# Will this change to a Trainium2 kernel pass its check?

The kernel runs 3 model parts in a row (gemma1b, dsv2, olmo1) on the 8 cores of one Trainium2 chip. It is written with Tile and Bass and kept as a source tree under src/, which a build step joins into one file. The check builds it, runs it in the instruction-level simulator with the race detector on, and compares the outputs with a reference. The source before the change passes.

## The change

~~~diff
--- a/src/common/stream.py
+++ b/src/common/stream.py
@@ -5,13 +5,19 @@
     def __init__(self, k, depth=16):
         self.k, self.depth, self.count = k, depth, 0
         self.ring = [k.tc.alloc_semaphore(f"stream{i}") for i in range(depth)]
-    def load(self, out, in_, after=(), run=None):
+        self.issued = []
+    def load(self, out, in_, after=(), run=None, ahead=None):
         sp = self.k.sp
         sp.wait(after)
         turn, slot = divmod(self.count, self.depth)
         self.count += 1
         if turn:
             sp.wait(Mark(self.ring[slot], 16 * turn))
+        if ahead:
+            sp.wait(self.issued[-ahead])
         sp.eng.dma_start(out=out, in_=in_, **({"max_dma_last_dim": run} if run else {})).then_inc(self.ring[slot], 16)
-        return Mark(self.ring[slot], 16 * (turn + 1))
+        self.issued.append(Mark(self.ring[slot], 16 * (turn + 1)))
+        return self.issued[-1]
+    def pieces(self, pairs, after=(), run=None, ahead=None):
+        return [self.load(out, in_, after, run, ahead) for out, in_ in pairs]
 
--- a/src/dsv2/inputs.py
+++ b/src/dsv2/inputs.py
@@ -2,7 +2,7 @@
 from src.common.consts import Batch
 from src.common.kit import BF
 from src.common.stream import tiles
-from src.dsv2.config import FF, HIDDEN, PARTS
+from src.dsv2.config import FF, HIDDEN
 def load_small(k):
     batch = Batch(k, k.pool, "dsv2_small")
     for name in ("cos", "sin"):
@@ -12,20 +12,24 @@
     kv, raw = tiles(k.ins["dsv2_w_kv"], 0, 16), k.sb["d_wkv_raw"]
     k.m["d_wkv_raw"] = [k.stream.load(raw[:, :, 0:128], kv[:, :, bass.ds((k.sp_pid // 2) * 128, 128)], after),
                         k.stream.load(raw[:, :, 128:192], kv[:, :, 512:576])]
-def load_tiles(k, name, k0, k1, after=()):
+def load_tiles(k, name, k0, k1, after=(), step=16, ahead=None):
     out = {"w_q": "d_wq_raw", "w_lift": "d_lift", "w_o": "d_wo"}[name]
-    k.m.setdefault(("loaded", out), []).append(k.stream.load(k.sb[out][:, k0:k1, :], tiles(k.ins[f"dsv2_{name}"], k0, k1), after))
-def load_up(k, name, part, half, after=()):
-    (h0, n), k0 = PARTS[part], 8 * half
-    out = k.sb[f"d_{name}"][:, FF * k0 : FF * (k0 + 8)].rearrange("p (k c) -> p k c", c=FF)[:, :, h0 : h0 + n]
-    k.m.setdefault((f"d_{name}", part), []).append(k.stream.load(out, tiles(k.ins[f"dsv2_w_{name}"], k0, k0 + 8)[:, :, h0 : h0 + n], after))
+    pairs = [(k.sb[out][:, i : min(i + step, k1), :], tiles(k.ins[f"dsv2_{name}"], i, min(i + step, k1))) for i in range(k0, k1, step)]
+    k.m["loaded", out] = k.stream.pieces(pairs, after, ahead=ahead)
+def load_up(k, name, after=(), ahead=None):
+    out = k.sb[f"d_{name}"][:, 0 : 16 * FF].rearrange("p (k c) -> p k c", c=FF)
+    src = tiles(k.ins[f"dsv2_w_{name}"], 0, 16)
+    k.m[f"d_{name}"] = k.stream.pieces([(out[:, i, :], src[:, i, :]) for i in range(16)], after, ahead=ahead)
 def zero_down(k):
     for rows in (slice(32, 64), slice(64, 128)):
         k.pool.wait(k.pool.last)
         k.m["d_down zeros"] = k.pool.done(k.nc.gpsimd.memset(k.sb["d_down"][rows, 5, :], 0.0))
-def load_down(k, hidden, after):
-    for j in hidden:
+def load_down(k, ahead=None):
+    k.m["d_down"] = []
+    for j in range(6):
         rows = 128 if j < 5 else HIDDEN[5][1]
-        src = k.ins["dsv2_w_down"][128 * j : 128 * j + rows, :]
-        k.m.setdefault("d_down", []).append(k.stream.load(k.sb["d_down"][0:rows, j, :], src, [after, k.m["folded"], k.m["d_down zeros"], k.m["d_prob", 1, 1]], run=1024))
+        for cols in (slice(0, 1024), slice(1024, 2048)):
+            out, src = k.sb["d_down"][0:rows, j, cols], k.ins["dsv2_w_down"][128 * j : 128 * j + rows, cols]
+            after = [k.m["folded"], k.m["d_down zeros"], k.m["d_prob", 1, 1] if j == 4 else None]
+            k.m["d_down"].append(k.stream.load(out, src, after, run=1024, ahead=ahead))
 
--- a/src/dsv2/mlp.py
+++ b/src/dsv2/mlp.py
@@ -8,7 +8,7 @@
     k.m["d_zeros"] = k.pool.done(k.nc.gpsimd.memset(k.sb["d_a"][:, FF : FF + PAD], 0.0))
 def up(k, g, part, which, k0=0, k1=16):
     sb, w, bank, (h0, n) = k.sb, ("d_gate", "d_up")[which], BANKS[part][which], PARTS[part]
-    k.pe.wait(k.m[w, part], k.m["xg", g], k.banks.free[bank] if k0 == 0 else None)
+    k.pe.wait(k.m[w], k.m["xg", g], k.banks.free[bank] if k0 == 0 else None)
     for kt in range(k0, k1):
         t = mm(k, k.banks.acc(bank, 128, n), sb[f"xg{g}"][:, kt // 2, 128 * (kt % 2) : 128 * (kt % 2) + 128],
                sb[w][:, FF * kt + h0 : FF * kt + h0 + n], kt == 0, kt == 15, mark=kt == k1 - 1)
--- a/src/gemma1b/inputs.py
+++ b/src/gemma1b/inputs.py
@@ -35,10 +35,10 @@
     k.m["x48"] = [k.stream.load(x48[16 * g : 16 * g + 16, :], x[bass.ds(k.sp_pid * 16 + 128 * g, 16), :]) for g in range(GROUPS)]
 def load_out(k):
     k.m["w_o"] = k.stream.load(k.sb["w_o"][:], tiles(k.ins["gemma1b_w_o"], 0, 2))
-def load_up(k, name, part, k0, k1, after=()):
+def load_up(k, name, part, k0, k1, after=(), ahead=None):
     c0, c1 = PARTS[part]
     out = k.sb[name][:, FF * k0 : FF * k1].rearrange("p (k c) -> p k c", c=FF)[:, :, c0:c1]
-    k.m.setdefault((name, part), []).append(k.stream.load(out, tiles(k.ins[f"gemma1b_{name}"], k0, k1)[:, :, c0:c1], after))
+    k.m.setdefault((name, part), []).append(k.stream.load(out, tiles(k.ins[f"gemma1b_{name}"], k0, k1)[:, :, c0:c1], after, ahead=ahead))
 def load_down(k, k0, k1, after=()):
     down, n, full = k.ins["gemma1b_w_down"], HIDDEN[-1][1], min(k1, 6)
     if k0 < full:
--- a/src/olmo1/inputs.py
+++ b/src/olmo1/inputs.py
@@ -1,16 +1,17 @@
 from src.common.stream import tiles
 def _slots(cache, first, count):
     return cache[first // 2 : (first + count) // 2].rearrange("b h s e -> s (b h) e")
-def load_keys(k, n, after=()):
+def load_keys(k, n, after=(), ahead=None):
     rows = k.ins["olmo1_k_past"][16 * n : 16 * n + 16].rearrange("b h s e -> (b h s) e").rearrange("(g p i) e -> p g (i e)", p=128, i=8)
     out = k.sb["o_kT"][:, 32 * n : 32 * n + 32, :].rearrange("p (g i) e -> p g (i e)", g=4)
-    k.m["keys", n] = k.stream.load(out, rows, after)
-def load_projection(k, i, after):
+    k.m["keys", n] = k.stream.pieces([(out[:, g, :], rows[:, g, :]) for g in range(4)], after, run=1024, ahead=ahead)
+def load_projection(k, i, after, ahead=None):
     w = k.ins[f"olmo1_w_{'qkv'[i]}"]
-    k.m["o_w", i] = [k.stream.load(k.sb["o_w"][:, i, k0 : k0 + 8], tiles(w, k0, k0 + 8), after) for k0 in (0, 8)]
-def load_values(k, part, after=()):
+    k.m["o_w", i] = k.stream.pieces([(k.sb["o_w"][:, i, k0 : k0 + 4], tiles(w, k0, k0 + 4)) for k0 in range(0, 16, 4)], after, ahead=ahead)
+def load_values(k, part, after=(), ahead=None):
     out = k.sb["o_v0"][:, 16 * part : 16 * part + 16, :] if part < 4 else k.sb[f"o_v{part - 3}"][:]
-    k.m["o_v", part] = k.stream.load(out, _slots(k.ins["olmo1_v_past"], 16 * part, 16), after)
+    src = _slots(k.ins["olmo1_v_past"], 16 * part, 16)
+    k.m["o_v", part] = k.stream.pieces([(out[:, i : i + 8, :], src[:, i : i + 8, :]) for i in (0, 8)], after, ahead=ahead)
 def load_wo(k, after):
     k.m["o_wo"] = k.stream.load(k.sb["o_wo"][:], tiles(k.ins["olmo1_w_o"], 0, 16), after)
 
--- a/src/olmo1/project.py
+++ b/src/olmo1/project.py
@@ -28,7 +28,7 @@
     k.pe.wait(k.banks.free[bank], k.m["eps"])
     mm(k, k.banks.acc(bank, 128, 288), k.sb["ones"][:], k.sb["zero"][:].to_broadcast([128, 288]), True, False)
     for piece in (0, 1):
-        k.pe.wait(k.m["o_cg"][piece], [k.m["o_w", i][piece] for i in range(3)])
+        k.pe.wait(k.m["o_cg"][piece], [k.m["o_w", i][2 * piece : 2 * piece + 2] for i in range(3)])
         for part in range(6):
             for j in range(8 * piece, 8 * piece + 8):
                 t = mm(k, out[:, part, :], k.sb["o_w"][:, part // 2, j, 128 * (part % 2) : 128 * (part % 2) + 128], k.sb["o_cg"][:, j, :],
--- a/src/phases/attention.py
+++ b/src/phases/attention.py
@@ -119,6 +119,8 @@
     first_queries(k)
     inputs.load_up(k, "w_up", 0, 6, 9, k.m["w parts", 0].ready)
     inputs.load_up(k, "w_gate", 1, 0, 9)
+    for k0 in (0, 3, 6):
+        inputs.load_up(k, "w_up", 1, k0, k0 + 3, ahead=2)
     second_queries(k)
     residual(k)
     act_tables.use(k, "gelu")
--- a/src/phases/dsv2.py
+++ b/src/phases/dsv2.py
@@ -3,21 +3,10 @@
 from src.gemma1b import finish
 from src.gemma1b import mlp as g_mlp
 from src.phases.mlp import late, late_gelu
-def stream_before(k):
-    inputs.load_up(k, "gate", 0, 0, [k.m["y", 0].ready, k.m["x1", 2], k.m["y_attn", 1]])
-    inputs.load_up(k, "gate", 0, 1, k.m["y", 1].ready)
-def stream_behind(k, sent):
-    if sent == "kvT":
-        inputs.load_tiles(k, "w_o", 0, 16, [k.m["kvT", 0].read, k.m["w parts", 1].read])
-        inputs.load_up(k, "up", 0, 0)
-    elif sent == "d_mix":
-        inputs.load_up(k, "up", 0, 1, k.m["d_mix", 0].read)
-        inputs.load_up(k, "gate", 1, 0)
-    else:
-        inputs.load_up(k, "gate", 1, 1, k.m["xg", 0].read)
-        for half in (0, 1):
-            inputs.load_up(k, "up", 1, half)
-        inputs.load_down(k, range(6), ())
+def stream_for_mlp(k):
+    inputs.load_up(k, "gate", [k.m["y", 0].ready, k.m["x1", 2], k.m["y_attn", 1], k.m["w parts", 1].read], 4)
+    inputs.load_tiles(k, "w_o", 0, 16, step=2, ahead=4)
+    inputs.load_up(k, "up", ahead=4)
 def projections(k, g, banks):
     project.rotary(k, g, banks[0])
     for part, bank in zip((2, 0), banks[1:]):
@@ -35,7 +24,6 @@
     projections(k, 0, banks)
     project.query(k, 0, 1, banks[3])
     take_projections(k, 0, banks, (4, 5))
-    stream_behind(k, "kvT")
     late(k, 5)
     late(k, 6)
     lift.latent_squares(k, 0)
@@ -58,7 +46,6 @@
     project.query(k, 1, 1, banks[3])
     for h in (0, 1):
         attend.mix(k, 0, h, h)
-    stream_behind(k, "d_mix")
     take_projections(k, 1, banks, (7, 2))
     for g in (0, 1):
         finish.spread_rows(k, g)
@@ -80,7 +67,7 @@
         attend.scores(k, 1, h, h)
     attend.exps(k, 1, (0, 1))
     attend.probs(k, 1)
-    stream_behind(k, "xg")
+    inputs.load_down(k, 4)
     g_mlp.down_part(k, 2, 0, 3, False)
     for h, bank in ((0, 4), (1, 5)):
         attend.turn_probs(k, 1, h, bank)
@@ -93,7 +80,7 @@
     finish.turn_all_rows(k, 0, (6, 7))
     finish.turn_all_rows(k, 1, (6, 7))
 def dsv2_attention(k):
-    stream_before(k)
+    stream_for_mlp(k)
     first_half(k)
     second_half(k)
 
--- a/src/phases/last.py
+++ b/src/phases/last.py
@@ -10,7 +10,7 @@
     mlp.up(k, 0, 0, 1)
     mlp.hidden(k, 0, 0)
     for n in range(3):
-        inputs.load_keys(k, n, k.m["up done", 2])
+        inputs.load_keys(k, n, k.m["up done", 2], 4)
     out.w_o(k, 1, 4)
     out.take(k, 1, 4)
     mlp.up(k, 0, 1, 0, 0, 8)
@@ -34,16 +34,16 @@
     mlp.send_first(k)
 def stream_for_olmo1(k):
     for i in range(3):
-        inputs.load_projection(k, i, [k.m["rows", "y0_0"], k.m["rows", "y0_1"], k.m["down 1", 2], k.m["seeded", 1]])
+        inputs.load_projection(k, i, [k.m["rows", "y0_0"], k.m["rows", "y0_1"], k.m["down 1", 2], k.m["seeded", 1]], 4)
     for part in (0, 1):
-        inputs.load_values(k, part, [k.m["query", 1, 1], k.m["kn", 1, 1], k.m["d_v", 1]])
+        inputs.load_values(k, part, [k.m["query", 1, 1], k.m["kn", 1, 1], k.m["d_v", 1]], 4)
     for part in (2, 3):
-        inputs.load_values(k, part, k.m["d_out", 1])
+        inputs.load_values(k, part, k.m["d_out", 1], 4)
 def second_group(k):
     project.prepare(k)
     finish.turn_rows(k, 2, (6, 7))
     for part in (4, 5):
-        inputs.load_values(k, part, k.m["y0 read"])
+        inputs.load_values(k, part, k.m["y0 read"], 4)
     inputs.load_wo(k, k.m["d_mix", 1].read)
     out.scales(k, 1)
     mlp.up(k, 1, 0, 0)
--- a/src/phases/mlp.py
+++ b/src/phases/mlp.py
@@ -5,8 +5,7 @@
 from src.gemma1b import attend, finish, inputs, mlp, out
 UP = ((0, 2), (1, 3))
 def stream_for_dsv2(k):
-    inputs.load_up(k, "w_up", 1, 0, 9, k.m["hT", 0])
-    d_inputs.load_kv(k)
+    d_inputs.load_kv(k, k.m["hT", 0].read)
     d_inputs.load_tiles(k, "w_lift", 0, 4)
     inputs.load_down(k, 0, 3)
     inputs.load_down(k, 3, 7)
~~~

## Review

The change moves many weight loads of src/phases/dsv2.py and src/phases/mlp.py earlier and adds an ahead wait in src/common/stream.py. Which files does src/ hold, so that memory placement and semaphores can be found?

~~~text
$ wc -l src/*
     1 src/NAME
   206 src/build.py
     3 src/common/act_tables.py
    41 src/common/arena.py
    10 src/common/banks.py
    99 src/common/consts.py
    28 src/common/exchange.py
    19 src/common/finished.py
    35 src/common/kit.py
    29 src/common/lanes.py
    38 src/common/norms.py
    28 src/common/ops.py
    32 src/common/softmax.py
    16 src/common/stream.py
     7 src/common/warm.py
    35 src/dsv2/attend.py
     8 src/dsv2/config.py
    44 src/dsv2/fold.py
    30 src/dsv2/inputs.py
    37 src/dsv2/lift.py
    83 src/dsv2/mlp.py
    47 src/dsv2/out.py
    33 src/dsv2/plan.py
    57 src/dsv2/project.py
    40 src/gemma1b/attend.py
    10 src/gemma1b/config.py
    61 src/gemma1b/finish.py
    67 src/gemma1b/inputs.py
    61 src/gemma1b/mlp.py
    95 src/gemma1b/out.py
    33 src/gemma1b/plan.py
    65 src/gemma1b/qkv.py
    20 src/gemma1b/tables.py
    73 src/gemma1b/turn_x.py
    37 src/main.py
    59 src/olmo1/attend.py
     4 src/olmo1/config.py
    15 src/olmo1/inputs.py
    11 src/olmo1/keys.py
    11 src/olmo1/out.py
    16 src/olmo1/plan.py
    55 src/olmo1/project.py
   124 src/phases/attention.py
    98 src/phases/dsv2.py
     4 src/phases/keys.py
    90 src/phases/last.py
    67 src/phases/mlp.py
    12 src/schedule.py
  2094 total
~~~

The listing names three plan.py files. Which tensors does src/dsv2/plan.py place, and at which offsets?

~~~text
$ cat -n src/dsv2/plan.py | sed -n '1,33p'
1	from src.common.kit import BF, F32
2	from src.dsv2.config import EACH, FF, GROUPS, PAD
3	def place(k):
4	    row = k.sb.row
5	    row("C", 0, ("d_wq", [128, 9, 384], BF), ("d_wkv", [128, 9, 192], BF), ("d_lift", [128, 4, 512], BF), ("d_wo", [128, 16, 256], BF),
6	        ("d_down", [128, 6, 2048], BF))
7	    at = row("C", 24704, ("d_wq_raw", [128, 16, 384], BF), ("d_wkv_raw", [128, 16, 192], BF))
8	    assert at <= k.sb.at["d_down"] + 5 * 4096
9	    row("A", 0, ("d_gate", [128, 16 * FF], BF), ("d_up", [128, 16 * FF], BF))
10	    at = row("D", 43712, *((f"yr{h}", [128, 8, 11, 16], BF) for h in (0, 1)),
11	             *((f"kvT{h}", [128, 512], BF) for h in (0, 1)), *((f"kv_src{h}", [128, 64], BF) for h in (0, 1)),
12	             *((f"k_raw{h}", [128, 128], BF) for h in (0, 1)))
13	    at = row("D", at, ("qn", [128, 2, 256], BF), ("q_raw", [128, 256], BF), ("q_rot", [128, 256], BF), ("d_t1", [128, 128], F32),
14	        ("d_t2", [128, 128], F32), ("d_cosT", [128, 256], BF), ("d_sinT", [128, 256], BF), ("d_mix_src", [128, 2, 128], BF),
15	        ("k_rot", [128, 256], BF), ("kn", [128, 2, 256], BF), ("fold", [128, 384], F32))
16	    assert k.sb.at["fold"] == 58304 and at <= 60096
17	    row("D", 56768, ("fold2", [128, 384], F32))
18	    row("D", 60096, ("x2", [128, 2, 256], F32))
19	    row("D", 0, ("lat_sq0", [128, 4, 128], BF), ("lat_r0", [128, 128], F32), ("d_prob0", [128, 2, 128], F32), ("d_probn0", [128, 2, 128], BF),
20	        ("d_probT0", [128, 2, 128], BF), ("d_v", [128, 2, 256], BF), ("d_mix0", [128, 8, 2, 128], BF))
21	    row("D", 8704, ("lat_sq1", [128, 4, 128], BF), ("lat_r1", [128, 128], F32), ("d_probn1", [128, 2, 256], BF), ("d_probT1", [128, 2, 256], BF))
22	    row("D", 13280, ("d_mix1", [128, 8, 2, 128], BF))
23	    row("D", 17376, ("xg1", [128, 8, 258], BF))
24	    row("C", 41088, ("d_prob1", [128, 2, 256], F32))
25	    row("D", 27136, ("xg0", [128, 8, 258], BF), ("xg_src", [128, 2, 258], BF))
26	    row("D", 2560, ("x2_sq", [128, 2, 256], BF))
27	    row("D", 42176, ("d_th", [128, 384], F32))
28	    row("D", 1024, ("d_a", [128, FF + PAD], BF))
29	    row("D", 3584, ("y1_tok", [128, 2, 256], BF), *((f"d_hid{g}", [128, 6, EACH], BF) for g in range(GROUPS)), ("x2b", [128, 2, 256], BF))
30	    row("D", 7680, ("y1f", [48, 256], BF))
31	    row("D", 8704, *((f"d_y_src{g}", [128, 8, 2, EACH], BF) for g in range(GROUPS)))
32	    for g, place_ in enumerate((21536, 32768)):
33	        row("D", place_, (f"d_y_dst{g}", [128, 8, 2, EACH], BF))
~~~

Next, which offsets does src/gemma1b/plan.py give to w_up, w_gate and the x tensors?

~~~text
$ cat -n src/gemma1b/plan.py | sed -n '1,33p'
1	from src.common.kit import BF, F32
2	from src.gemma1b.config import EACH, FF, GROUPS, KT, OWN, PAD
3	BLOCK = 8704
4	def place(k):
5	    row = k.sb.row
6	    row("A", 0, ("x_tok", [128, 3, 1152], BF), ("xT", [128, 9, 384], BF), ("w_k", [128, 9, 256], BF), ("w_v", [128, 9, 256], BF),
7	        ("w_q", [128, 9, 256], BF), ("w_o", [128, 2, 1152], BF),
8	        *((f"w_{way}{a}", [128 - 64 * a, 1152], BF) for way in ("src", "dst") for a in (0, 1)))
9	    row("B", 0, ("w_gate", [128, KT * FF + PAD], BF), ("w_up", [128, KT * FF + PAD], BF), ("w_down", [128, 7, 1152], BF))
10	    row("B", 24576, *((f"y0_side{g}", [128, KT, 128], BF) for g in (0, 1)))
11	    row("D", 43712, ("y0_rows0", [128, 1152], BF))
12	    row("D", 58560, ("y0_rows1", [128, 768], BF))
13	    row("D", 59840, ("pairs", [128, 64], BF), ("pairs8", [64, 32], BF))
14	    k.sb.tiny("y0_rows2", [128, 384], BF)
15	    row("C", 22656, ("junk", [128, 3, 1152], BF), ("x48", [48, 1152], BF))
16	    at = row("D", 0, ("mask", [128, 2, 384], BF), ("cos", [128, 3, 128], BF), ("sin", [128, 3, 128], BF), ("head_gains", [1, 512], BF),
17	             ("ck", [128, 3, 256], F32), ("sk", [128, 3, 256], F32), ("cq", [128, 2, 256], F32), ("sq", [128, 2, 256], F32),
18	             ("kT", [128, 2, 384], BF), ("qT", [128, 2, 192], BF), ("v", [128, 3, 256], BF), ("t1", [128, 2, 256], F32),
19	             ("t2", [128, 2, 256], F32), ("kr", [128, 3, 256], BF), ("prob", [128, 2, 384], F32), ("probn", [128, 2, 384], BF),
20	             ("probT", [128, 3, 192], BF))
21	    at = row("D", at, ("mixT", [128, 2, 192], BF), ("cos_q", [128, 2, 128], BF), ("sin_q", [128, 2, 128], BF))
22	    assert at <= 32768
23	    at = row("D", 32768, ("xo", [128, KT, OWN], BF), ("x1", [128, KT, OWN], F32), ("nsq", [128, KT, OWN], BF), ("yg", [128, KT, OWN], F32))
24	    for g in range(GROUPS):
25	        at = row("D", at, (f"h_src{g}", [128, KT, EACH], BF), (f"yr_src{g}", [128, KT + 2, EACH], BF))
26	    at = row("D", at, ("y0_tok", [16, 1152], BF))
27	    assert at <= 43712
28	    for g in range(GROUPS):
29	        row("D", BLOCK * g + 4096, (f"y_src{g}", [128, 1152], BF), (f"y_dst{g}", [128, 1152], BF))
30	    row("D", BLOCK * 2, ("hT2", [128, 8, KT, EACH], BF), ("hid2", [128, 7, 128], BF), ("gate2", [128, 7, 128], BF))
31	    at = row("D", 43712, *((f"hT{g}", [128, 8, KT, EACH], BF) for g in (0, 1)), *((f"hid{g}", [128, 7, 128], BF) for g in (0, 1)),
32	             ("act1", [128, 2, 128], BF))
33	    assert at <= 58304
~~~

src/dsv2/plan.py puts d_gate and, behind it, d_up in zone A from offset 0 on, over bytes of the gemma tensors, and d_prob1 at C 41088 to 43136, inside row 4 of d_down (39040 to 43136). What does src/phases/mlp.py issue before the dsv2 phase?

~~~text
$ cat -n src/phases/mlp.py | sed -n '1,67p'
1	from src.common import act_tables
2	from src.common.warm import warm
3	from src.dsv2 import fold
4	from src.dsv2 import inputs as d_inputs
5	from src.gemma1b import attend, finish, inputs, mlp, out
6	UP = ((0, 2), (1, 3))
7	def stream_for_dsv2(k):
8	    inputs.load_up(k, "w_up", 1, 0, 9, k.m["hT", 0])
9	    d_inputs.load_kv(k)
10	    d_inputs.load_tiles(k, "w_lift", 0, 4)
11	    inputs.load_down(k, 0, 3)
12	    inputs.load_down(k, 3, 7)
13	    d_inputs.load_tiles(k, "w_q", 0, 16, [k.m["head scale", "q", 1], k.m["xo"]])
14	def beside_up(k, n):
15	    return {
16	        0: [lambda: attend.turn_probs(k, 1, 4), lambda: attend.mix(k, 1, 5)],
17	        1: [lambda: out.partial(k, 1, (6, 7, 5))],
18	        2: [lambda: fold.turn_tables(k, 4)],
19	        9: [lambda: out.late_residual(k, 0, 4, 5)],
20	        11: [lambda: out.late_residual(k, 1, 4, 5)],
21	        12: [lambda: out.late_residual(k, 2, 4, 5)],
22	        13: [lambda: out.late_residual(k, 3, 4, 5)],
23	    }.get(n, []) + {
24	        7: [lambda: fold.fold_tile(k, "wkv", 0), lambda: fold.fold_tile(k, "wkv", 1)],
25	        8: [lambda: fold.fold_tile(k, "wkv", 2), lambda: fold.fold_tile(k, "wkv", 3)],
26	        9: [lambda: fold.fold_tile(k, "wkv", 4), lambda: fold.fold_lift(k, 0)],
27	        10: [lambda: fold.fold_tile(k, "wkv", 5), lambda: fold.fold_lift(k, 1)],
28	        11: [lambda: fold.fold_tile(k, "wkv", 6), lambda: fold.fold_lift(k, 2)],
29	        12: [lambda: fold.fold_tile(k, "wkv", 7), lambda: fold.fold_lift(k, 3)],
30	        13: [lambda: fold.fold_tile(k, "wkv", 8)],
31	    }.get(n, [])
32	def late(k, j):
33	    mlp.late_tile(k, 2, j, UP[j % 2])
34	def gemma1b_mlp(k):
35	    for n, (g, j) in enumerate([(g, j) for js in (range(4), range(4, 7)) for g in (0, 1) for j in js]):
36	        mlp.up_tile(k, g, j, UP[j % 2])
37	        for step in beside_up(k, n):
38	            step()
39	    act_tables.use(k, "exp")
40	    for n, bank in enumerate((4, 5, 6, 7, 4, 5)):
41	        mlp.down_part(k, n // 3, n % 3, bank, n % 3 == 1)
42	        if n > 2:
43	            fold.fold_tile(k, "wq", n - 3)
44	    d_inputs.zero_down(k)
45	    for j in (3, 4):
46	        fold.fold_tile(k, "wq", j)
47	    warm(k, 6, 6)
48	    finish.start(k, 0, 7)
49	    finish.end(k, 0, 4)
50	    late(k, 0)
51	    finish.send(k, 0, 5)
52	    fold.fold_tile(k, "wq", 5)
53	    late(k, 1)
54	    late(k, 2)
55	    finish.start(k, 1, 6)
56	    fold.fold_tile(k, "wq", 6)
57	    finish.end(k, 1, 7)
58	    late(k, 3)
59	    finish.send(k, 1, 4)
60	    for j in (7, 8):
61	        fold.fold_tile(k, "wq", j)
62	    late(k, 4)
63	def late_gelu(k):
64	    act_tables.use(k, "gelu")
65	    mlp.late_gelu(k, 2)
66	    act_tables.use(k, "exp")
67	    mlp.late_product(k, 2)
~~~

load_kv moves from being behind w_up part 1 to waiting on hT 0 read, and gate, w_o and up now all stand ahead of first_half. Hazards: H1 lost waits on the bytes of d_gate, d_up, d_wo, d_lift, d_wkv_raw and d_down; H2 ring counts; H3 the SP queue blocking. What objects does src/common/exchange.py give as ready and read, and what does the bare k.m entry of an exchange mean as a wait (H1)?

~~~text
$ cat -n src/common/exchange.py | sed -n '1,28p'
1	from concourse import mybir
2	from src.common.lanes import Mark
3	F32 = mybir.dt.float32
4	class Exchange:
5	    def __init__(self, k):
6	        self.k, self.sends = k, 0
7	        self.all_read = []
8	    def _send(self, after, out, in_, **word):
9	        pool = self.k.pool
10	        pool.wait(after)
11	        n, self.sends = self.sends, self.sends + 1
12	        arrived, read = self.k.tc.alloc_semaphore(f"arrived{n}"), self.k.tc.alloc_semaphore(f"read{n}")
13	        trigger = pool.eng.remote_dma_broadcast_einops(out, in_, remote_sem=arrived, local_sem=read, **word)
14	        mark = Mark(arrived, trigger.ins.remote_sem_inc())
15	        mark.read = Mark(read, pool.eng.remote_dma_broadcast_local_sem_inc)
16	        mark.ready = after
17	        self.all_read.append(mark.read)
18	        return mark
19	    def prime(self):
20	        sb = self.k.sb
21	        if "prime_src" not in sb.tensors:
22	            self.k.m["prime_src"] = self.k.pool.done(self.k.nc.gpsimd.memset(sb.tiny("prime_src", [128, 2], F32)[:], 0.0))
23	        landing = sb.tiny(f"prime{self.sends}", [128, 8, 2], F32)
24	        self.all_read.append(self.gather(landing[:], sb["prime_src"][:], "R p c -> S p R c", after=[self.k.m["prime_src"]]))
25	    def gather(self, out, in_, word=None, after=()):
26	        return self._send(after, out, in_, repeat=word or "R p f -> S R p f")
27	    def scatter(self, out, in_, word, after=()):
28	        return self._send(after, out, in_, rearrange=word)
~~~

An exchange mark is the arrival, .read the local completion, and .ready the producer marks. Next, where does src/dsv2/fold.py set the folded mark, and which of its steps read the raw tensors d_wq_raw and d_wkv_raw (H1)?

~~~text
$ cat -n src/dsv2/fold.py | sed -n '1,44p'
1	from src.common.kit import ACT, ALU, BF
2	from src.common.ops import activate, copy, stt, ts, turn
3	def _pairs(out, src, temp):
4	    if out.shape[1] == 192:
5	        return [(out, src, temp)]
6	    by_head = lambda a: a.rearrange("p (h c) -> p h c", h=2)
7	    return [(by_head(out[:, 0:256]), by_head(src)[:, :, 0:128], by_head(temp)[:, :, 0:128]),
8	            (by_head(out[:, 256:384]), by_head(src)[:, :, 128:192], by_head(temp)[:, :, 128:192])]
9	def fold_tile(k, what, j):
10	    sb, dve, g, room = k.sb, k.dve, k.g["d_a"], ("fold", "fold2")[j % 2]
11	    dest, raw, n = sb[f"d_{what}"], sb[f"d_{what}_raw"], {"wkv": 192, "wq": 384}[what]
12	    temp, ready = sb[room][:, 0:n], [k.m.get(f"d_{what}_raw"), k.m.get(("loaded", f"d_{what}_raw")), k.m["gains"]]
13	    dve.wait(ready)
14	    if j < 7:
15	        k.act.wait(ready, k.m.get(("folded", room)))
16	        dve.wait(activate(k, temp, raw[:, j + 9, :], ACT.Copy, scale=g[:, j + 9 : j + 10]))
17	    for out, src, t in _pairs(dest[:, j, :], raw[:, j, :], temp):
18	        if j < 7:
19	            a = stt(dve, out, src, g[:, j : j + 1], t, ALU.mult, ALU.add)
20	        else:
21	            a = ts(dve, out, src, g[:, j : j + 1], ALU.mult)
22	    k.m["folded"] = k.m["folded", room] = k.m[f"d_{what}"] = a
23	def fold_lift(k, j):
24	    k.act.wait(k.m["loaded", "d_lift"], k.m["gains"])
25	    k.m["d_lift"] = activate(k, k.sb["d_lift"][:, j, :], k.sb["d_lift"][:, j, :], ACT.Copy, scale=k.g["d_c"][:, j : j + 1])
26	def _wide(k):
27	    return k.sb["fold"][:].bitcast(BF)[:, 0:512].rearrange("p (a b c d) -> p a b c d", a=2, b=2, c=4)
28	def spread_tables(k):
29	    k.pool.wait(k.m["dsv2_small"])
30	    for at, name in enumerate(("cos", "sin")):
31	        for i in (0, 1):
32	            k.m["wide"] = copy(k.pool, _wide(k)[:, at, i], k.sb[f"d_{name}"][:, i, :].unsqueeze(1).to_broadcast([128, 4, 32]))
33	def turn_tables(k, bank):
34	    wide = _wide(k)
35	    k.pe.wait(k.m["wide"], k.banks.free[bank])
36	    for at in (0, 1):
37	        for i in (0, 1):
38	            src = wide[:, at, i].rearrange("p a b -> p (a b)")
39	            t = turn(k, k.banks.turn(bank, 128, 128, 256 * at + 128 * i), src, k.c["ident"], mark=i == 1)
40	    k.act.wait(t)
41	    from_psum = lambda name, at: k.act.done(k.nc.scalar.copy(k.sb[name][:], k.banks.turn(bank, 128, 256, at)))
42	    from_psum("d_cosT", 0)
43	    k.m["d_tables"] = k.banks.free[bank] = from_psum("d_sinT", 256)
44	    k.m["folded", "fold"] = t
~~~

src/dsv2/fold.py shows that folded is set by the DVE instructions that read raw tiles 0 to 8, and that for j below 7 they follow the Act read of raw tile j + 9 through dve.wait. Which tensors are placed in zones A, B or C, in all of src/?

~~~text
$ grep -rnE 'row\("[ABC]"|put\(|"junk"|"x48"|zone' src
src/olmo1/plan.py:4:    row("B", 0, ("o_kT", [128, 96, 128], BF), ("o_w", [128, 3, 16, 256], BF))
src/olmo1/plan.py:5:    at = row("C", 0, ("o_v0", [128, 64, 128], BF), ("o_c", [128, 16, 48], BF), ("o_sq", [128, 16, 48], BF), ("o_mix", [128, 8, 2, 48], BF))
src/olmo1/plan.py:7:    row("A", 44160, ("y1T", [128, 8, 2, 48], BF))
src/gemma1b/inputs.py:34:    x, x48 = k.ins["gemma1b_x"], k.sb["x48"]
src/gemma1b/inputs.py:35:    k.m["x48"] = [k.stream.load(x48[16 * g : 16 * g + 16, :], x[bass.ds(k.sp_pid * 16 + 128 * g, 16), :]) for g in range(GROUPS)]
src/gemma1b/turn_x.py:39:    k.act.wait(k.m["x"][i], k.m["junk"] if i == 2 else None)
src/gemma1b/turn_x.py:40:    k.m["x_ssq", i] = activate(k, sb["junk"][:, i, :], sb["x_tok"][:, i, :], ACT.Square, accum=sb["x_ssq"][:, i : i + 1])
src/gemma1b/turn_x.py:69:    k.pe.wait(k.m["x48"], k.banks.free[bank])
src/gemma1b/turn_x.py:71:        t = turn(k, k.banks.turn(bank, 128, OWN, OWN * kt), k.sb["x48"][:, 128 * kt : 128 * kt + 128], k.c["ident"][0:48, 0:48], mark=kt == KT - 1)
src/gemma1b/plan.py:6:    row("A", 0, ("x_tok", [128, 3, 1152], BF), ("xT", [128, 9, 384], BF), ("w_k", [128, 9, 256], BF), ("w_v", [128, 9, 256], BF),
src/gemma1b/plan.py:9:    row("B", 0, ("w_gate", [128, KT * FF + PAD], BF), ("w_up", [128, KT * FF + PAD], BF), ("w_down", [128, 7, 1152], BF))
src/gemma1b/plan.py:10:    row("B", 24576, *((f"y0_side{g}", [128, KT, 128], BF) for g in (0, 1)))
src/gemma1b/plan.py:15:    row("C", 22656, ("junk", [128, 3, 1152], BF), ("x48", [48, 1152], BF))
src/gemma1b/qkv.py:38:    k.act.wait(k.m["proj", what, i], k.m.get("junk"))
src/gemma1b/qkv.py:39:    a = k.m["junk"] = activate(k, sb["junk"][0:n, 2, 0:256], src, ACT.Square, accum=ssq)
src/phases/last.py:74:        k.finished.output(k.sp, name)
src/schedule.py:10:        k.finished.output(k.act, name)
src/common/finished.py:6:    def output(self, lane, name):
src/common/arena.py:12:    def put(self, name, shape, dtype, zone, at):
src/common/arena.py:16:        start, room = ZONES[zone]
src/common/arena.py:17:        assert at % 32 == 0 and at + size <= room, (name, zone, at, size, room)
src/common/arena.py:27:        return self.put(name, shape, dtype, "CONST", at)
src/common/arena.py:28:    def row(self, zone, at, *items):
src/common/arena.py:33:            self.put(name, shape, dtype, zone, at)
src/dsv2/plan.py:5:    row("C", 0, ("d_wq", [128, 9, 384], BF), ("d_wkv", [128, 9, 192], BF), ("d_lift", [128, 4, 512], BF), ("d_wo", [128, 16, 256], BF),
src/dsv2/plan.py:7:    at = row("C", 24704, ("d_wq_raw", [128, 16, 384], BF), ("d_wkv_raw", [128, 16, 192], BF))
src/dsv2/plan.py:9:    row("A", 0, ("d_gate", [128, 16 * FF], BF), ("d_up", [128, 16 * FF], BF))
src/dsv2/plan.py:24:    row("C", 41088, ("d_prob1", [128, 2, 256], F32))
~~~

Next, how does src/gemma1b/out.py order w_src and w_dst with the marks w parts, y_attn and x1 (H1 for d_up), and which mark is set for hT 0?

~~~text
$ cat -n src/gemma1b/out.py | sed -n '1,80p'
1	from src.common.kit import ALU, F32
2	from src.common.norms import over_tiles, over_tokens, pooled_end, pooled_start, squares, token_scale
3	from src.common.ops import act_copy, copy, mm, tt
4	from src.gemma1b.attend import ROWS
5	from src.gemma1b.config import D, EACH, KT, OWN
6	def partial(k, a, banks):
7	    sb, n, src = k.sb, ROWS[a], k.sb[f"w_src{a}"]
8	    k.pe.wait(k.m["mixT", a], k.m["w_o"])
9	    parts = []
10	    for c, bank in enumerate(banks):
11	        k.pe.wait(k.banks.free[bank])
12	        cols, y = slice(384 * c, 384 * c + 384), k.banks.acc(bank, n, 384)
13	        for half in (0, 1):
14	            t = mm(k, y, sb["mixT"][:, half, 128 * a : 128 * a + n], sb["w_o"][:, half, cols], half == 0, half == 1, mark=half == 1)
15	        lane = k.act if c == 1 else k.dve
16	        lane.wait(t)
17	        e = k.banks.free[bank] = act_copy(k, src[:, cols], y) if c == 1 else copy(k.dve, src[:, cols], y)
18	        parts.append(e)
19	    k.m["w parts", a] = k.exchange.scatter(sb[f"w_dst{a}"][:], src[:], "R (S q) c -> S (R q) c", after=parts)
20	def over_heads(k, a, bank):
21	    k.pe.wait(k.m["w parts", a], k.m["heads16"], k.m["heads8"], k.banks.free[bank])
22	    n = ROWS[a] // 8
23	    out = k.banks.acc(bank, 128, 2 * KT * n).rearrange("p (r k t) -> p k r t", r=2, k=KT)
24	    for m in range(KT):
25	        t = mm(k, out[:, m], k.sb[f"w_dst{a}"][:, 128 * m : 128 * m + 128], k.sb["heads8" if a else "heads16"][:], True, True, mark=m == KT - 1)
26	    k.m["y_attn", a] = t
27	def own(g):
28	    return slice(EACH * g, EACH * g + EACH)
29	def norm_room(k, g):
30	    return k.sb["nsq"][:, :, own(g)], k.sb["yg"][:, :, own(g)]
31	def norm_start(k, g, y, ready, gain):
32	    sq, yg = norm_room(k, g)
33	    a = k.m["norm sq", g] = squares(k, y, ready, sq)
34	    k.dve.wait(a, k.m["gains"])
35	    k.m["norm gained", g] = tt(k.dve, yg, y, over_tokens(gain, EACH), ALU.mult)
36	    return k.m["norm gained", g]
37	def norm_end(k, g, bank):
38	    (sq, yg), scale = norm_room(k, g), k.sb["n_scale"][:, own(g)]
39	    c = token_scale(k, sq, k.m["norm sq", g], scale, D, bank)
40	    k.dve.wait(k.m["norm gained", g], c)
41	    return tt(k.dve, yg, yg, over_tiles(scale, KT), ALU.mult)
42	def _natural(x, count):
43	    return x.rearrange("p k (g t r) -> p g k t r", g=count, r=2)
44	def _gain_first(k, a, y_bank):
45	    sb, first, count = k.sb, 2 * a, 2 - a
46	    cols = slice(EACH * first, EACH * (first + count))
47	    y = k.banks.acc(y_bank, 128, 2 * KT * 8 * count).rearrange("p (r k g t) -> p g k t r", r=2, k=KT, g=count)
48	    sq = [squares(k, y[:, i], k.m["y_attn", a], _natural(sb["nsq"][:, :, cols], count)[:, i]) for i in range(count)]
49	    gain = k.g["g_a2"].unsqueeze(2).unsqueeze(3).to_broadcast([128, KT, EACH // 2, 2])
50	    k.dve.wait(sq, k.m["gains"])
51	    for i in range(count):
52	        out = _natural(sb["yg"][:, :, cols], count)[:, i]
53	        k.m["norm gained", first + i] = k.banks.free[y_bank] = tt(k.dve, out, y[:, i], gain, ALU.mult)
54	    return sq, cols
55	def first_norm(k, y_bank, bank):
56	    sq, cols = _gain_first(k, 0, y_bank)
57	    scale = k.sb.tiny("n_scale", [128, OWN], F32)[:, cols]
58	    k.m["scale1"] = token_scale(k, k.sb["nsq"][:, :, cols], sq, scale, D, bank)
59	def second_start(k, g, scale=None, ready=None):
60	    sb, t, (_, yg) = k.sb, own(g), norm_room(k, g)
61	    k.dve.wait(k.m["norm gained", g], ready or k.m["scale1"])
62	    a = tt(k.dve, yg, yg, over_tiles(sb["n_scale"][:, t] if scale is None else scale, KT), ALU.mult)
63	    k.dve.wait(a, k.m["xo"])
64	    b = k.m["x1", g] = tt(k.dve, sb["x1"][:, :, t], yg, sb["xo"][:, :, t], ALU.add)
65	    k.dve.wait(b)
66	    k.m["x1 gained", g] = tt(k.dve, yg, sb["x1"][:, :, t], over_tokens(k.g["g_m"], EACH), ALU.mult)
67	    return a
68	def second_squares(k, g):
69	    k.m["x1 sq", g] = squares(k, k.sb["x1"][:, :, own(g)], k.m["x1", g], norm_room(k, g)[0])
70	def _h(k, g, scale, ready):
71	    k.dve.wait(k.m["x1 gained", g], ready)
72	    k.m["h", g] = tt(k.dve, k.sb[f"h_src{g}"][:], norm_room(k, g)[1], over_tiles(scale, KT), ALU.mult)
73	    return k.m["h", g]
74	def send(k, g, after=()):
75	    k.m["hT", g] = k.exchange.gather(k.sb[f"hT{g}"][:], k.sb[f"h_src{g}"][:], "R p k t -> S p R k t", after=[k.m["h", g], *after])
76	def second_end(k, g, bank):
77	    scale = k.sb["n_scale"][:, own(g)]
78	    _h(k, g, scale, token_scale(k, norm_room(k, g)[0], k.m["x1 sq", g], scale, D, bank))
79	def late_residual(k, step, y_bank, bank):
80	    sb = k.sb
~~~

In A the listed tenants that share bytes with d_gate and d_up are the gemma tensors of src/gemma1b/plan.py. Next, what do probs and exps in src/dsv2/attend.py read and write around d_prob1, and what does the mark d_prob 1 1 follow?

~~~text
$ cat -n src/dsv2/attend.py | sed -n '1,35p'
1	from src.common.ops import act_copy, copy, mm, turn
2	from src.common.softmax import row_exps, row_probs
3	from src.dsv2.config import SCALE
4	def scores(k, g, h, bank):
5	    sb, rot, keys, q = k.sb, slice(64 * h, 64 * h + 64), 128 * (g + 1), slice(128 * g, 128 * g + 128)
6	    k.pe.wait([(k.m["kn", i, h], k.m["k_rot", i]) for i in range(g + 1)], k.m["query", g, h], k.m["q_rot", g], k.banks.free[bank])
7	    s = k.banks.acc(bank, 128, keys)
8	    mm(k, s, sb["qn"][:, h, q], sb["kn"][:, h, 0:keys], True, False)
9	    mm(k, s, sb["q_rot"][rot, q], sb["k_rot"][rot, 0:keys], False, False)
10	    t = mm(k, s[:, keys - 128 : keys], k.c["ident"], k.c["tri"], False, True, mark=True)
11	    k.m["d_scores", g, h] = (s, t, sb[f"d_prob{g}"][:, h, :], sb[f"d_probn{g}"][:, h, :])
12	def _parts(k, g):
13	    return [k.m["d_scores", g, 0], k.m["d_scores", g, 1]]
14	def exps(k, g, banks):
15	    k.m["d_exps", g] = row_exps(k, f"d{g}", _parts(k, g), SCALE)
16	    for h in (0, 1):
17	        k.banks.free[banks[h]] = k.m["d_exps", g][h]
18	def probs(k, g):
19	    k.m["d_prob", g, 0], k.m["d_prob", g, 1] = row_probs(k, f"d{g}", _parts(k, g), k.m["d_exps", g])
20	def turn_probs(k, g, h, bank):
21	    sb = k.sb
22	    k.pe.wait(k.m["d_prob", g, h], k.banks.free[bank])
23	    for b in range(g + 1):
24	        t = turn(k, k.banks.turn(bank, 128, 128, 128 * b), sb[f"d_probn{g}"][:, h, 128 * b : 128 * b + 128], k.c["ident"], mark=b == g)
25	    k.dve.wait(t)
26	    k.m["d_probT", g, h] = k.banks.free[bank] = copy(k.dve, sb[f"d_probT{g}"][:, h, :], k.banks.turn(bank, 128, 128 * (g + 1)))
27	def mix(k, g, h, bank):
28	    sb, out = k.sb, k.banks.acc(bank, 128, 128)
29	    k.pe.wait(k.m["d_probT", g, h], [k.m["d_v", i] for i in range(g + 1)], k.banks.free[bank])
30	    for b in range(g + 1):
31	        t = mm(k, out, sb["d_v"][:, b, 128 * h : 128 * h + 128], sb[f"d_probT{g}"][:, h, 128 * b : 128 * b + 128], b == 0, b == g, mark=b == g)
32	    k.act.wait(t, k.m["d_mix", 0].read if g else None)
33	    e = k.banks.free[bank] = act_copy(k, sb["d_mix_src"][:, h, :], out)
34	    if h:
35	        k.m["d_mix", g] = k.exchange.gather(sb[f"d_mix{g}"][:], sb["d_mix_src"][:], "R p h t -> S p R h t", after=[e])
~~~

w_q now lacks the hT 0 arrival above junk (C 22656 to 29568). Does head scale q 1 in src/gemma1b/qkv.py follow the last write of junk?

~~~text
$ cat -n src/gemma1b/qkv.py | sed -n '28,65p'
28	def _rows(what, i):
29	    return 64 if (what, i) == ("q", 1) else 128
30	def _scale(k, what, i):
31	    n, at = _rows(what, i), i + 3 * (what == "q")
32	    return k.sb["h_ssq"][0:n, at : at + 1], k.sb["h_rr"][0:n, at : at + 1]
33	def scales(k, what, i):
34	    sb, n = k.sb, _rows(what, i)
35	    if "h_ssq" not in sb.tensors:
36	        sb.tiny("h_ssq", [128, 5], F32), sb.tiny("h_rr", [128, 5], F32)
37	    src, (ssq, rr) = k.banks.acc(BANK[what, i], n, 256), _scale(k, what, i)
38	    k.act.wait(k.m["proj", what, i], k.m.get("junk"))
39	    a = k.m["junk"] = activate(k, sb["junk"][0:n, 2, 0:256], src, ACT.Square, accum=ssq)
40	    ew, ew_ready = (sb["x_ew"], k.m["ew", i]) if what == "k" else (sb["q_ew"], k.m["q ew", i])
41	    k.act.wait(a, ew_ready)
42	    k.m["head scale", what, i] = rsqrt(k, rr, rr, ssq, 1.0 / 256, ew[0:n, i : i + 1])
43	def rotate(k, what, i, slot, room=None):
44	    room = slot if room is None else room
45	    sb, dve, pool, n = k.sb, k.dve, k.pool, _rows(what, i)
46	    src, (_, rr) = k.banks.acc(BANK[what, i], n, 256), _scale(k, what, i)
47	    dve.wait(k.m["head scale", what, i], k.m["table", what] if what == "k" else k.m["table", what, i], k.m.get(("t free", slot)))
48	    c, s = "c" + what, "s" + what
49	    t1, t2, kr = sb["t1"][0:n, slot, :], sb["t2"][0:n, slot, :], sb["kr"][0:n, room, :]
50	    stt(dve, t1, src, rr, sb[c][0:n, i, :], ALU.mult, ALU.mult)
51	    a = stt(dve, t2, src, rr, sb[s][0:n, i, :], ALU.mult, ALU.mult)
52	    k.banks.free[BANK[what, i]] = a
53	    pool.wait(a, k.m.get(("kr free", room)))
54	    tt(pool, kr[:, 0:128], t1[:, 0:128], t2[:, 128:256], ALU.subtract)
55	    k.m["t free", slot] = k.m["kr", what, i] = tt(pool, kr[:, 128:256], t1[:, 128:256], t2[:, 0:128], ALU.add)
56	def turn_rotated(k, what, i, slot):
57	    sb, n, bank = k.sb, _rows(what, i), BANK[what, i]
58	    k.pe.wait(k.m["kr", what, i], k.banks.free[bank])
59	    for half in (0, 1):
60	        t = turn(k, k.banks.turn(bank, 128, n, n * half), sb["kr"][0:n, slot, 128 * half : 128 * half + 128], k.c["ident"][0:n, 0:n], mark=half == 1)
61	    k.m["kr free", slot] = t
62	    k.dve.wait(t)
63	    e = copy(k.dve, sb[f"{what}T"][:, :, 128 * i : 128 * i + n], k.banks.turn(bank, 128, 2 * n).rearrange("p (h t) -> p h t", h=2))
64	    k.banks.free[bank] = e
65	    k.m.setdefault(f"{what}T", []).append(e)
~~~

Next, does the mark d_prob 1 1 from row_probs in src/common/softmax.py follow both heads' reads of d_prob1?

~~~text
$ cat -n src/common/softmax.py | sed -n '1,32p'
1	from src.common.kit import ACT, ALU, F32
2	from src.common.ops import activate, rowmax, ts
3	def _column(k, name, i, s):
4	    return k.sb[name][0 : s.shape[0], i : i + 1]
5	def row_exps(k, name, parts, scale):
6	    for n in ("top", "sum"):
7	        k.sb.tiny(f"{name}_{n}", [128, len(parts)], F32)
8	    top, total = (lambda i, s: _column(k, f"{name}_top", i, s)), (lambda i, s: _column(k, f"{name}_sum", i, s))
9	    maxima = []
10	    for i, (s, ready, _, _) in enumerate(parts):
11	        k.dve.wait(ready)
12	        maxima.append(rowmax(k, top(i, s), s))
13	    for i, (s, _, _, _) in enumerate(parts):
14	        k.dve.wait(maxima[i])
15	        maxima[i] = ts(k.dve, top(i, s), top(i, s), -scale, ALU.mult)
16	    reads = []
17	    for i, (s, _, e, _) in enumerate(parts):
18	        k.act.wait(maxima[i])
19	        reads.append(activate(k, e, s, ACT.Exp, scale=scale, bias=top(i, s), accum=total(i, s)))
20	    return reads
21	def row_probs(k, name, parts, reads):
22	    done = []
23	    for i, (s, _, e, p) in enumerate(parts):
24	        k.dve.wait(reads[i])
25	        total = _column(k, f"{name}_sum", i, s)
26	        a = k.dve.done(k.nc.vector.reciprocal(total, total))
27	        k.dve.wait(a)
28	        done.append(ts(k.dve, p, e, total, ALU.mult))
29	    return done
30	def row_softmax(k, name, parts, scale):
31	    reads = row_exps(k, name, parts, scale)
32	    return row_probs(k, name, parts, reads), reads
~~~

Last, does xo in src/gemma1b/turn_x.py follow the last PE read of x48 (C 29568 to 31872), which d_wq_raw overwrites?

~~~text
$ cat -n src/gemma1b/turn_x.py | sed -n '34,73p'
34	    k.m["pick"] = copy(k.dve, k.sb.tiny("pick", [128, 64], F32)[:], k.c["ident"][:, bass.ds(k.dve_pid % 2, 64, step=2)])
35	def token_squares(k, i):
36	    sb = k.sb
37	    if i == 0:
38	        sb.tiny("x_ssq", [128, 3], F32)
39	    k.act.wait(k.m["x"][i], k.m["junk"] if i == 2 else None)
40	    k.m["x_ssq", i] = activate(k, sb["junk"][:, i, :], sb["x_tok"][:, i, :], ACT.Square, accum=sb["x_ssq"][:, i : i + 1])
41	def token_ew(k, i0, i1):
42	    sb, c = k.sb, slice(i0, i1)
43	    if i0 == 0:
44	        for n in ("x_w", "x_r", "x_ew"):
45	            sb.tiny(n, [128, 3], F32)
46	    k.dve.wait([k.m["x_ssq", i] for i in range(i0, i1)])
47	    a = ts(k.dve, sb["x_w"][:, c], sb["x_ssq"][:, c], 1.0 / 1152, ALU.mult, EPS, ALU.add)
48	    k.dve.wait(a)
49	    b = ts(k.dve, sb["x_ew"][:, c], sb["x_w"][:, c], EPS, ALU.mult)
50	    for i in range(i0, i1):
51	        k.m["ew", i] = b
52	def token_scales(k, i0, i1):
53	    sb, r = k.sb, k.sb["x_r"][:, i0:i1]
54	    k.act.wait([k.m["x_ssq", i] for i in range(i0, i1)], k.m["eps"])
55	    e = rsqrt(k, r, r, sb["x_ssq"][:, i0:i1], 1.0 / 1152, sb["eps"][:])
56	    for i in range(i0, i1):
57	        k.m["r", i] = e
58	def own_ew(k, i, bank):
59	    sb, n = k.sb, 64 * (2 - i)
60	    if i == 0:
61	        sb.tiny("q_ew", [128, 2], F32)
62	    out = k.banks.acc(bank, n, 1)
63	    for part, j in enumerate((0, 1) if i == 0 else (2,)):
64	        k.pe.wait(k.m["ew", j], k.m["pick"], k.banks.free[bank])
65	        t = mm(k, out[64 * part : 64 * part + 64, :], sb["pick"][:], sb["x_ew"][:, j : j + 1], True, True, mark=True)
66	    k.dve.wait(t)
67	    k.m["q ew", i] = k.banks.free[bank] = copy(k.dve, sb["q_ew"][0:n, i : i + 1], out)
68	def own_x(k, bank):
69	    k.pe.wait(k.m["x48"], k.banks.free[bank])
70	    for kt in range(KT):
71	        t = turn(k, k.banks.turn(bank, 128, OWN, OWN * kt), k.sb["x48"][:, 128 * kt : 128 * kt + 128], k.c["ident"][0:48, 0:48], mark=kt == KT - 1)
72	    k.dve.wait(t)
73	    k.m["xo"] = k.banks.free[bank] = copy(k.dve, k.sb["xo"][:], k.banks.turn(bank, 128, 432).rearrange("p (k t) -> p k t", k=KT))
~~~

xo follows the PE turns of x48, head scale q 1 follows the last Act write of junk, and d_prob 1 1 is the later DVE read of d_prob1. No hazard that was worked through fires; the library's handling of the new transfer shapes was not read and stays open. Does the changed kernel pass the check?

## Verdict

1. The change splits loads, adds an SP wait on an earlier load, moves w_up part 1, d_gate, d_wo and d_up forward, and drops the arrival wait on hT 0 and the waits kvT 0 read, d_mix 0 read, xg 0 read and y 1 ready.
2. Zone B: no tenant precedes w_up.
3. Zone A: d_up covers w_q, w_o, w_src and w_dst. y_attn 1, y 0 ready and w parts 1 read stand ahead.
4. Zone C: d_wo, d_lift and d_wkv_raw have no earlier tenant. w_q over junk and x48 waits head scale q 1 (qkv.py 39 to 42) and xo (turn_x.py 73).
5. d_down, the heaviest risk: d_prob1 (41088 to 43136) lies wholly in row 4 (39040 to 43136), which waits d_prob 1 1, the second DVE read (softmax.py 28). The other rows wait folded, behind the raw reads.
6. Ring: a slot is reused after its own count; ahead waits for loads already issued, so SP cannot block on itself. project.py takes pieces 2p and 2p+1.
7. Open: library limits on the new transfer shapes, likely harmless.

Forecast: passes.

## The check

~~~text
tile_stack_gemma1b_dsv2_olmo1.py: 46 modules, 1934 lines
Relative error of output 0 in the simulator: 5.175e-03
Relative error of output 1 in the simulator: 6.796e-03
Relative error of output 2 in the simulator: 7.738e-03
1 passed
~~~

## What the pass rests on

The check passed with relative errors up to 7.738e-03, so the forecast held, but it does not show which wait carries the safety. The heaviest one named is d_prob 1 1, kept for row 4 of d_down alone. How does the kernel fail when only that wait is taken away?

In src/dsv2/inputs.py the wait on d_prob 1 1 holds both halves of row 4 of d_down (C 39040 to 43136) until DVE has read d_prob1 (C 41088 to 43136) for the second head. The remaining waits of the after list, folded and d_down zeros, come from the fold and the memset and say nothing of the Act exps that write d_prob1 or the DVE products that read it. Without the wait, the transfer into columns 1024 to 2048 and those accesses touch the same bytes with no order between them.

~~~diff
--- a/src/dsv2/inputs.py
+++ b/src/dsv2/inputs.py
@@ -30,6 +30,6 @@
         rows = 128 if j < 5 else HIDDEN[5][1]
         for cols in (slice(0, 1024), slice(1024, 2048)):
             out, src = k.sb["d_down"][0:rows, j, cols], k.ins["dsv2_w_down"][128 * j : 128 * j + rows, cols]
-            after = [k.m["folded"], k.m["d_down zeros"], k.m["d_prob", 1, 1] if j == 4 else None]
+            after = [k.m["folded"], k.m["d_down zeros"]]
             k.m["d_down"].append(k.stream.load(out, src, after, run=1024, ahead=ahead))
 
~~~

Data race: the race detector should stop the run with a RaceCondition between the SP transfer into d_down row 4 and an Act or DVE access to d_prob1; a bad read on the same bytes is the less likely form.

~~~text
tile_stack_gemma1b_dsv2_olmo1.py: 46 modules, 1934 lines
E   concourse.bass_interp.WorkerRaceCondition: Worker process crashed during simulation: 1 (exit code 1), 2 (exit code 1), 3 (exit code 1), 5 (exit code 1), 6 (exit code 1), 7 (exit code 1), 8 (exit code 1)
E   Worker 1 raised bass_rust.RaceCondition: Single-core race (core 0)
E   WRITE(timed_kernel/d_prob1_204) without proper synchronization with prior op WRITE(timed_kernel/d_down_165) that updates stream8 to 80, but this WRITE only waited on stream8 >= 48. The prior op is SDMA packets on HWDGE queue of SP (qSPDynamicHW) engines 0,1,2,3,4,5,6,7,8,9,10,11,12,13,14,15 (#72 on engine 0).
E   Prior Instruction I-2254 :  SP DMACopy wait:S[stream4]>=80 out=[dt.bfloat16@timed_kernel/d_down_165_set+9216:[[12288, 128], [512, 2], [1, 512]]] in=[dt.bfloat16@dsv2_w_down_set+1049600:[[2048, 128], [512, 2], [1, 512]]] queue=qSPDynamicHW mode=Copy oob_is_err=True cce_op=AluOpType.bypass single_packet=False ant_dge_precooked=True  update:S[stream8]+=16 layer=timed_kernel
E   Current Instruction I-2222 : ACT Activation wait:S[lane_dve]>=187 out=[dt.float32@timed_kernel/d_prob1_204_set:[[512, 128], [1, 256]], dt.float32@timed_kernel/d1_sum_2212_set:[[2, 128], [1, 1]]] in=[dt.float32@bank0_set:[[512, 128], [1, 256]], dt.float32@timed_kernel/d1_top_2211_set:[[2, 128], [1, 1]], 0.093819419, 0] func=ActivationFunctionType.Exp  update:S[lane_act]++1 layer=timed_kernel
E   Prior WRITE AP: PhysicalAccessPattern(ap=[[12288, 128], [512, 2], [1, 512]], offset=9216, dtype=dt.bfloat16, dynamic_ap_info=None, memref='timed_kernel/d_down_165', memsetref='timed_kernel/d_down_165_set', shape_register=None, bass_ap=None)
E   Current WRITE AP: PhysicalAccessPattern(ap=[[512, 128], [1, 256]], offset=0, dtype=dt.float32, dynamic_ap_info=None, memref='timed_kernel/d_prob1_204', memsetref='timed_kernel/d_prob1_204_set', shape_register=None, bass_ap=None)
E   Shadow view of prior WRITE:1072
E   Shadow view of current WRITE:1334
E   Prior Instruction Traceback:
E     File "test_sim_stack_gemma1b_dsv2_olmo1.py", line 1161, in test_tile_stack_gemma1b_dsv2_olmo1
E       _rtest()
E     File "test_sim_stack_gemma1b_dsv2_olmo1.py", line 867, in test_tile_stack_gemma1b_dsv2_olmo1
E       _ret = tile_stack_gemma1b_dsv2_olmo1_kernel(tc, ins, outs)
E     File "src/main.py:26, in tile_stack_gemma1b_dsv2_olmo1_kernel
E       schedule__run(k)
E     File "src/schedule.py:6, in schedule__run
E       phases_dsv2__dsv2_attention(k)
E     File "src/phases/dsv2.py:85, in phases_dsv2__dsv2_attention
E       phases_dsv2__second_half(k)
E     File "src/phases/dsv2.py:70, in phases_dsv2__second_half
E       dsv2_inputs__load_down(k, 4)
E     File "src/dsv2/inputs.py:34, in dsv2_inputs__load_down
E       k.m["d_down"].append(k.stream.load(out, src, after, run=1024, ahead=ahead))
E     File "src/common/stream.py:18, in load
E       sp.eng.dma_start(out=out, in_=in_, **({"max_dma_last_dim": run} if run else {})).then_inc(self.ring[slot], 16)
E   Current Instruction Traceback:
E     File "test_sim_stack_gemma1b_dsv2_olmo1.py", line 1161, in test_tile_stack_gemma1b_dsv2_olmo1
E       _rtest()
E     File "test_sim_stack_gemma1b_dsv2_olmo1.py", line 867, in test_tile_stack_gemma1b_dsv2_olmo1
E       _ret = tile_stack_gemma1b_dsv2_olmo1_kernel(tc, ins, outs)
E     File "src/main.py:26, in tile_stack_gemma1b_dsv2_olmo1_kernel
E       schedule__run(k)
E     File "src/schedule.py:6, in schedule__run
E       phases_dsv2__dsv2_attention(k)
E     File "src/phases/dsv2.py:85, in phases_dsv2__dsv2_attention
E       phases_dsv2__second_half(k)
E     File "src/phases/dsv2.py:68, in phases_dsv2__second_half
E       dsv2_attend__exps(k, 1, (0, 1))
E     File "src/dsv2/attend.py:15, in dsv2_attend__exps
...
E     File "src/common/ops.py:10, in common_ops__activate
E       return k.act.done(k.nc.scalar.activation(out, in_, func, scale=scale, accum_out=accum, **kw))
E   caused by RuntimeError: in instruction I-2222: OpDebugInfo(OpDebugInfoData { op_name: None, tensorizer_id: None, filename: Some("tile_stack_gemma1b_dsv2_olmo1.py"), lineno: Some(309), bass_funcname: Some("common_ops__activate"), kernel_name: Some("test_tile_stack_gemma1b_dsv2_olmo1:timed_kernel"), 
E   (The other workers' errors are in this exception's `raised`, and on stderr.)
1 failed
~~~

## Why

In src/dsv2/inputs.py the changed load_down names d_prob 1 1 as a wait for row 4 of d_down alone. src/dsv2/plan.py places d_prob1 at C 41088 to 43136, the bytes of that row's columns 1024 to 2048. The changed kernel passed. With that wait removed and nothing else changed, the run ended in a RaceCondition on core 0: the Act exponential wrote d_prob1 without synchronization with the SP transfer into those columns, having waited for stream8 at 48 where the transfer raises it to 80. The runs do not isolate the other moved loads, the dropped exchange waits or the ahead waits. In these runs, the load of d_down over the bytes of d_prob1 held while it waited for the last read of d_prob1, and raced once it did not.

Read before the verdict: src/dsv2/plan.py:1-33, src/gemma1b/plan.py:1-33, src/phases/mlp.py:1-67, src/common/exchange.py:1-28, src/dsv2/fold.py:1-44, src/gemma1b/out.py:1-80, src/dsv2/attend.py:1-35, src/gemma1b/qkv.py:28-65, src/common/softmax.py:1-32, src/gemma1b/turn_x.py:34-73.
